# Will this change to a Trainium2 kernel pass its check?

The kernel runs 3 model parts in a row (bertl, mixerl, mpt1b) on the 8 cores of one Trainium2 chip. It is written with Tile and Bass and kept as a source tree under src/, which a build step joins into one file. The check builds it, runs it in the instruction-level simulator with the race detector on, and compares the outputs with a reference. The source before the change passes.

## The change

~~~diff
--- a/src/mpt1b/fold.py
+++ b/src/mpt1b/fold.py
@@ -2,13 +2,13 @@
 from src.common.weave import Done, Idle, Need, Step
 ALU = mybir.AluOpType
 def lane(k):
-    yield Need("mix1_sent")
+    yield Need("max1")
     g, each = k["g_p"], 4
     for j in range(8):
         w, v = k[f"w_pup{j // each}"][:, j % each, :], k[f"w_pup{2 + j // each}"][:, j % each, :]
         yield Idle("v")
-        k.nc.scalar.mul(v, v, g[:, 8 + j : 9 + j])
+        k.nc.vector.tensor_scalar(out=v, in0=v, scalar1=g[:, 8 + j : 9 + j], scalar2=None, op0=ALU.mult)
         k.nc.vector.scalar_tensor_tensor(out=w, in0=w, scalar=g[:, j : j + 1], in1=v, op0=ALU.mult, op1=ALU.add)
-        yield Step(v=1.2, s=1.2, slack=1.2)
+        yield Step(v=1.6, slack=1.6)
     yield Done("w_pup")
 
~~~

## Review

The change replaces the wait on "mix1_sent" in lane of src/mpt1b/fold.py by a wait on "max1" and moves the multiply from the scalar to the vector engine. Which lines of src/ set or wait on max1, mix1_sent, g_p and w_pup?

~~~text
$ grep -rnE 'mix1_sent|max1|g_p\b|w_pup' src
src/mpt1b/mlp.py:11:    yield Need("w_pup")
src/mpt1b/mlp.py:13:    w_up, w_down = Parts(k, "w_pup", 2, K_STEPS), Parts(k, "w_pdown", 4, HIDDEN_TILES)
src/mpt1b/plan.py:4:    **{f"w_pup{n}": Buf((128, 4, 1024), "load", "end" if n < 2 else "chan") for n in range(4)},
src/mpt1b/fold.py:5:    yield Need("mix1_sent")
src/mpt1b/fold.py:6:    g, each = k["g_p"], 4
src/mpt1b/fold.py:8:        w, v = k[f"w_pup{j // each}"][:, j % each, :], k[f"w_pup{2 + j // each}"][:, j % each, :]
src/mpt1b/fold.py:13:    yield Done("w_pup")
src/mpt1b/loads.py:10:    k.stream.add(pieces(k, "w_pup", "mpt1b_w_up"))
src/bertl/loads.py:17:    vectors |= {"b_tu": w["mixerl_b_tu0"], "g_c": w["mixerl_g_c0"], "b_c": w["mixerl_b_c0"], "b_cup": w["mixerl_b_c0up"], "g_p": w["mpt1b_g_m"]}
src/bertl/qkv.py:12:    yield Need(f"qk{seg}" if seg == 0 else "max1")
src/bertl/oproj.py:36:    yield Need("mix1_sent")
~~~

The grep showed Need("max1") in src/bertl/qkv.py line 12 and fold.py reading g_p, which src/bertl/loads.py line 17 puts among the vectors; no literal producer of max1 was printed. Where and when are the g_p columns loaded, and by which queue?

~~~text
$ cat -n src/bertl/loads.py | sed -n '1,60p'
1	from src.bertl.config import SEG_OWN
2	from src.bertl.inputs import load_first, load_rest
3	from src.common.columns import Columns
4	from src.common.rows import load_rows
5	from src.common.stream import Load, by_partition, by_rows, issue
6	from src.common.tokens import OWN, SEG_TILES, own_rows
7	def load_early(k):
8	    w, nc = k.ins, k.nc
9	    x = load_first(k)
10	    wq, wk, wv = (by_partition(k, f"w_{n}", w[f"bertl_w_{n}"]) for n in "qkv")
11	    issue(k, x[:2] + wq + x[2:4] + wk + x[4:] + wv)
12	    k.keep("columns_a", Columns(k, "a", {n: w[f"bertl_{n}"] for n in ("b_q", "b_k", "b_v")}, nc.scalar))
13	    load_rest(k)
14	def load_late(k):
15	    w, nc = k.ins, k.nc
16	    vectors = {n: w[f"bertl_{n}"] for n in ("b_up", "g_a", "b_a")}
17	    vectors |= {"b_tu": w["mixerl_b_tu0"], "g_c": w["mixerl_g_c0"], "b_c": w["mixerl_b_c0"], "b_cup": w["mixerl_b_c0up"], "g_p": w["mpt1b_g_m"]}
18	    k.keep("columns_b", Columns(k, "b", vectors, nc.gpsimd))
19	    issue(k, by_rows(k, "w_o", w["bertl_w_o"], 2))
20	    pid = nc.gpsimd.partition_id()
21	    for seg in range(2):
22	        t = k.keep(f"x_own{seg}", k.buf("x_own", seg))
23	        rows = [Load(t[n * OWN : (n + 1) * OWN, :], own_rows(w["bertl_x"], tile, pid)) for n, tile in enumerate(SEG_TILES[seg])]
24	        issue(k, rows + [Load(t[SEG_OWN : SEG_OWN + 1, :], w["bertl_b_o"][:].partition_broadcast(1))], nc.gpsimd)
25	    issue(k, by_rows(k, "w_up", w["bertl_w_up"]) + by_rows(k, "w_down", w["bertl_w_down"]))
26	def load_rows_late(k):
27	    w = k.ins
28	    load_rows(k, {"row_bd": w["bertl_b_down"]}, 1)
29	    load_rows(k, {"row_gm": w["bertl_g_m"], "row_bm": w["bertl_b_m"]})
~~~

The grep of names showed no literal Done for max1 or mix1_sent, so these names are likely built from format strings. Which lines of src/ contain Done or Need, and which of them can produce max1 and mix1_sent?

~~~text
$ grep -rnE 'Done\(|Need\(|_sent' src
src/mpt1b/norm.py:7:    yield Need("y1_crit")
src/mpt1b/norm.py:16:    yield Done("n3_sent")
src/mpt1b/norm.py:17:    yield Done("n3", 2.3, 2.8)
src/mpt1b/mlp.py:10:    yield Need("n3")
src/mpt1b/mlp.py:11:    yield Need("w_pup")
src/mpt1b/mlp.py:29:        yield Done(f"p{c}", 2.6, 1.5)
src/mpt1b/mlp.py:32:        yield Need(f"p{c}")
src/mpt1b/fold.py:5:    yield Need("mix1_sent")
src/mpt1b/fold.py:13:    yield Done("w_pup")
src/bertl/norm_m.py:14:    yield Need("x1c2")
src/bertl/norm_m.py:15:    yield Need("first_done")
src/bertl/norm_m.py:20:        yield Need(f"b_first{n}")
src/bertl/norm_m.py:25:    yield Need("b_rest0")
src/bertl/norm_m.py:31:    yield Need("n3_sent")
src/bertl/norm_m.py:34:    yield Done("y0_rest")
src/bertl/ffn.py:18:    return Done(f"b_{which}{n}", 2.6 if which == "first" else 6.0, 1.45 * (z - a))
src/bertl/ffn.py:22:        yield Need(f"x1_{n}")
src/bertl/ffn.py:33:    yield Done("first_done")
src/bertl/ffn.py:36:    yield Need("x1_3")
src/bertl/ffn.py:37:    yield Need("b_first2")
src/bertl/ffn.py:44:    yield Need("m_crit_sent")
src/bertl/ffn.py:46:    yield Done("b_rest_sent")
src/bertl/scores.py:7:    yield Need(f"qk{seg}")
src/bertl/scores.py:21:    yield Done(f"max{seg}", 0.1)
src/bertl/softmax.py:9:        yield Need(f"max{seg}")
src/bertl/softmax.py:14:        yield Need(f"v{seg}")
src/bertl/softmax.py:19:        yield Done(f"mix{seg}_sent")
src/bertl/softmax.py:20:        yield Done(f"mix{seg}", 3.0, 1.7)
src/bertl/qkv.py:12:    yield Need(f"qk{seg}" if seg == 0 else "max1")
src/bertl/qkv.py:16:    yield Done(f"v{seg}", 0.2)
src/bertl/qkv.py:19:        yield Done("columns_b")
src/bertl/qkv.py:40:    yield Done(f"qk{seg}", 0.2)
src/bertl/oproj.py:20:    yield Need(f"mix{seg}")
src/bertl/oproj.py:35:    yield Need("columns_b")
src/bertl/oproj.py:36:    yield Need("mix1_sent")
src/bertl/oproj.py:47:    yield Done(f"x1_{n}", 2.6, 1.2 + width * 0.075)
src/bertl/oproj.py:52:        yield Done(f"x1c{n}", 1.5)
src/schedule.py:18:    yield Need("columns_b")
src/schedule.py:25:    y0_first = (("hx_sent", 0, 1, 2), ("hx_sent", 1, 0, 2), ("delta_sent", 2, 512, 1))
src/schedule.py:27:        yield Need(event)
(66 lines in all)
~~~

load_late hands g_p to Columns "b" on gpsimd, and the list of Done and Need lines names src/bertl/scores.py line 21 for max1, softmax.py line 19 for mix1_sent and src/bertl/qkv.py line 19 for Done("columns_b"). In qkv.py, where are the columns filled relative to Need("max1") on line 12?

~~~text
$ cat -n src/bertl/qkv.py | sed -n '1,45p'
1	from concourse import mybir
2	from src.bertl.config import HEAD, HEADS, K_STEPS, SCALE, SEG
3	from src.bertl.inputs import flip_tile
4	from src.common.mm import chain_steps
5	from src.common.tokens import SEG_TILES
6	from src.common.weave import Done, Hold, Need, Step
7	ALU, ACT = mybir.AluOpType, mybir.ActivationFunctionType
8	def lane(k):
9	    for seg in range(2):
10	        yield from queries_and_keys(k, seg)
11	def values_lane(k, seg):
12	    yield Need(f"qk{seg}" if seg == 0 else "max1")
13	    k.nc.gpsimd.memset(k.keep(f"vA{seg}", k.buf("vA", seg))[:, :, :, HEAD : HEAD + 1], 1.0)
14	    yield from values(k, seg, 0, 4)
15	    yield from values(k, seg, 4, 1)
16	    yield Done(f"v{seg}", 0.2)
17	    if seg == 1:
18	        k["columns_b"].flip()
19	        yield Done("columns_b")
20	def queries_and_keys(k, seg):
21	    tiles = SEG_TILES[seg]
22	    for n in ("qT", "kT", "qA", "kA"):
23	        k.keep(n + str(seg), k.buf(n, seg))
24	    for n in "qk":
25	        k.nc.gpsimd.memset(k[f"{n}A{seg}"][HEAD:, :, :], 0.0)
26	    k.nc.gpsimd.memset(k[f"kA{seg}"][HEAD : HEAD + 1, :, :], 1.0)
27	    for t in tiles[:4]:
28	        yield flip_tile(k, t)
29	        if seg == 0:
30	            k.warmer.emit(2)
31	    if seg == 0:
32	        k["columns_a"].flip()
33	        k.nc.vector.tensor_scalar(out=k.keep("b_q8", k.buf("b_q8")), in0=k["b_q"], scalar1=SCALE, scalar2=None, op0=ALU.mult)
34	    yield from project(k, "q", seg, 0, 512)
35	    yield from project(k, "k", seg, 0, 512)
36	    yield flip_tile(k, tiles[4])
37	    yield from project(k, "q", seg, 512, 128)
38	    yield from project(k, "k", seg, 512, 128)
39	    yield augment(k, seg)
40	    yield Done(f"qk{seg}", 0.2)
41	def project(k, which, seg, lo, n):
42	    yield Hold("misc", True)
43	    ps, at, w = k.banks.misc(), seg * SEG + lo, k[f"w_{which}"]
44	    yield from chain_steps(k, ps[:, :n], [(w[:, j, :], k["xT"][:, j, at : at + n]) for j in range(K_STEPS)], n, 2 if n > 256 else 8)
45	    bias, scale = (k["b_q8"], SCALE) if which == "q" else (k["b_k"], 1.0)
~~~

The loads lines show g_p as one of the vectors of Columns "b", whose class is imported from src/common/columns.py. When does k["g_p"] come into being there, at the load or in a later step?

~~~text
$ cat -n src/common/columns.py | sed -n '1,50p'
1	from concourse import mybir
2	from src.common.stream import Load, issue
3	class Columns:
4	    def __init__(self, k, group, vectors, engine):
5	        self.k, self.raw, self.cols, self.at = k, k.buf(f"rows_{group}"), k.buf(f"cols_{group}"), 0
6	        loads = []
7	        for name, v in vectors.items():
8	            n = v.shape[0] // 128
9	            k.keep(name, self.cols[:, self.at : self.at + n])
10	            loads.append(Load(self.raw[self.at : self.at + n, :], v.rearrange("(j p) -> j p", p=128)))
11	            self.at += n
12	        issue(k, loads, engine)
13	    def flip(self):
14	        k, n = self.k, self.at
15	        ps = k.banks.single((128, 1024), mybir.dt.bfloat16)
16	        k.nc.tensor.transpose(ps[:, :n], self.raw[:n, :], k.consts.eye[:n, :n])
17	        k.nc.vector.tensor_copy(out=self.cols[:, :n], in_=ps[:, :n])
~~~

The list of Done and Need lines puts mix1_sent at src/bertl/softmax.py line 19, behind Need of v on line 14. Does that chain order the old fold lane behind whatever qkv.py does for segment 1?

~~~text
$ cat -n src/bertl/softmax.py | sed -n '1,40p'
1	from concourse import mybir
2	from src.bertl.config import HEAD, HEADS, SEG
3	from src.bertl.mix import send
4	from src.common.weave import Done, Hold, Need, Step
5	ALU, ACT = mybir.AluOpType, mybir.ActivationFunctionType
6	HALF = SEG // 2
7	def lane(k):
8	    for seg in range(2):
9	        yield Need(f"max{seg}")
10	        pT = [k.buf("pT", h) for h in range(HEADS)]
11	        for h in range(HEADS):
12	            for r in range(5):
13	                yield exponentials(k, seg, h, r, pT[h])
14	        yield Need(f"v{seg}")
15	        mix = k.keep(f"mix{seg}", k.buf("mix", seg))
16	        for tiles in ((0, 3), (3, 5)):
17	            yield from weigh(k, seg, *tiles, pT, mix)
18	        send(k, seg)
19	        yield Done(f"mix{seg}_sent")
20	        yield Done(f"mix{seg}", 3.0, 1.7)
21	def exponentials(k, seg, h, r, pT):
22	    nc, qA, kA, ps = k.nc, k[f"qA{seg}"], k[f"kA{seg}"], k.banks.pair()
23	    for c in range(2):
24	        nc.tensor.matmul(ps[:, c, :HALF], lhsT=kA[:, h, r * 128 : (r + 1) * 128], rhs=qA[:, h, c * HALF : (c + 1) * HALF], start=True, stop=True)
25	    nc.scalar.activation(out=pT[:, r, :].rearrange("p (c t) -> p c t", c=2), in_=ps[:, :, :HALF], func=ACT.Exp)
26	    return Step(pe=0.35, s=0.7, slack=0.9)
27	def weigh(k, seg, a, z, pT, mix):
28	    yield Hold("misc", True)
29	    nc, vA, n = k.nc, k[f"vA{seg}"], z - a
30	    ps, rsum = k.banks.misc((128, 3, HEADS, HEAD + 1)), k.turn("rsum")
31	    for t in range(a, z):
32	        for h in range(HEADS):
33	            for r in range(5):
34	                nc.tensor.matmul(ps[:, t - a, h, :], lhsT=pT[h][:, r, t * 128 : (t + 1) * 128], rhs=vA[:, r, h, :], start=r == 0, stop=r == 4)
35	        yield Step(pe=0.37)
36	    nc.vector.reciprocal(out=rsum[:, :n, :], in_=ps[:, :n, :, HEAD])
37	    nc.vector.tensor_tensor(out=mix[:, a:z, :, :], in0=ps[:, :n, :, :HEAD], in1=rsum[:, :n, :].unsqueeze(3).broadcast_to([128, n, HEADS, HEAD]), op=ALU.mult)
38	    yield Step(v=0.2 + n * 0.15)
39	    yield Hold("misc", False)
~~~

The list of Done and Need lines shows src/schedule.py line 18 waiting for columns_b, but no line that starts the lanes. In which order are the lanes listed there, and does the fold lane stand before or after the qkv lane?

~~~text
$ cat -n src/schedule.py | sed -n '1,75p'
1	from concourse import mybir
2	from src.bertl import ffn as bffn, loads as bloads, norm_m, oproj, qkv, scores, softmax
3	from src.common.outputs import gather_out
4	from src.common.warm import Warmer
5	from src.common.weave import Done, Idle, Need, Weaver
6	from src.mixerl import channel_ffn, channel_norm, fold, loads as mloads, token_mix, token_norm
7	from src.mpt1b import fold as pfold, loads as ploads, mlp, norm as pnorm
8	ENGINES = {mybir.EngineType.PE, mybir.EngineType.Activation, mybir.EngineType.DVE, mybir.EngineType.SP}
9	def spine(k):
10	    yield from norm_m.first(k)
11	    yield from token_norm.lane(k)
12	    yield from token_mix.lane(k)
13	    yield from channel_norm.lane(k)
14	def tail(k):
15	    yield from channel_ffn.finish(k, "crit")
16	    yield from pnorm.lane(k)
17	def side_work(k):
18	    yield Need("columns_b")
19	    yield Idle("v")
20	    yield mloads.prepare(k)
21	    yield Idle("v")
22	    yield fold.fold(k)
23	def outputs(k):
24	    y0, y1 = k.outs[0], k.outs[1]
25	    y0_first = (("hx_sent", 0, 1, 2), ("hx_sent", 1, 0, 2), ("delta_sent", 2, 512, 1))
26	    for event, n, row, step in y0_first:
27	        yield Need(event)
28	        gather_out(k, k.buf(f"y0_all_first{n}"), k["y0_first"][32 * n : 32 * n + 32, :], y0, ((2, row, step),))
29	        yield Done("y0_out", 0, 2.9)
30	    yield Need("n3_sent")
31	    yield Need("m_rest_sent")
32	    yield Need("y0_rest")
33	    gather_out(k, k.buf("y0_all_rest"), k["y0_rest"], y0, ((4, 768, 1),))
34	    gather_out(k, k.buf("y1_all_crit"), k["y1_crit"], y1, ((2, 1, 2),))
35	    yield Done("y0_rest_out", 0, 8.5)
36	    yield Need("y1_rest")
37	    gather_out(k, k.buf("y1_all_rest"), k["y1_rest"][32:, :], y1, ((2, 0, 2), (2, 512, 1)))
38	    yield Done("y1_out", 0, 5.7)
39	def run(k):
40	    with k.tc.manual_schedule(engines=ENGINES):
41	        bloads.load_early(k)
42	        k.warmer = Warmer(k)
43	        k.warmer.emit(9)
44	        bloads.load_late(k)
45	        mloads.load_up(k)
46	        ploads.load_up(k)
47	        bloads.load_rows_late(k)
48	        mloads.load_rest(k)
49	        Weaver(k.warmer).run([
50	            spine(k), tail(k), norm_m.rest(k), channel_ffn.finish(k, "rest"), outputs(k), mlp.finish(k),
51	            oproj.lane(k, 0), softmax.lane(k), scores.lane(k, 0), scores.lane(k, 1), oproj.lane(k, 1),
52	            channel_ffn.lane(k, "crit"), channel_norm.residual(k), side_work(k), pfold.lane(k), bffn.lane_first(k),
53	            qkv.lane(k), qkv.values_lane(k, 0), qkv.values_lane(k, 1), bffn.lane_rest(k), channel_ffn.lane(k, "rest"), mlp.lane(k),
54	        ])
~~~

fold.py imports Done, Idle, Need and Step from src/common/weave.py, so the order of emission is decided there. Which lines of that file define how a ready lane is picked, how Done times an event and what Idle does?

~~~text
$ grep -rnE '.*' src/common/weave.py
1:from typing import NamedTuple
2:COLUMNS = 1900.0
3:TINY = 0.065
4:class Step(NamedTuple):
5:    pe: float = 0.0
6:    v: float = 0.0
7:    s: float = 0.0
8:    slack: float = 0.0
9:    lag: float = 0.0
10:class Need(NamedTuple):
11:    event: str
12:class Done(NamedTuple):
13:    event: str
14:    lag: float = 0.0
15:    net: float = 0.0
16:class Idle(NamedTuple):
17:    engine: str
18:class Hold(NamedTuple):
19:    kind: str
20:    on: bool
21:def mm(n, columns):
22:    return n * max(columns / COLUMNS, TINY)
23:class Lane:
24:    def __init__(self, work):
25:        self.work, self.ready, self.need, self.last = work, 0.0, None, 0.0
26:class Weaver:
27:    def __init__(self, idle, begin=4.5, warm=17.0, slow=1.6):
28:        self.now, self.clock, self.events, self.net = begin, {"v": begin, "s": begin}, {}, 0.0
29:        self.warm, self.slow, self.idle, self.held = warm, slow, idle, set()
30:    def start(self, lane):
31:        if lane.need is None:
32:            return lane.ready
33:        if isinstance(lane.need, Hold):
34:            return None if lane.need.on and lane.need.kind in self.held else lane.ready
35:        if isinstance(lane.need, Idle):
36:            return max(lane.ready, self.clock[lane.need.engine])
37:        at = self.events.get(lane.need.event)
38:        return None if at is None else max(lane.ready, at)
39:    def step(self, lane):
40:        if isinstance(lane.need, Hold):
(74 lines in all)
~~~

qkv.py lines 17-19 emit the columns_b flip after values for segment 1, columns.py line 17 writes cols_b on vector, and softmax.py line 14 needs v1 before mix1_sent; the fold lane stands before values_lane in schedule.py. The weave.py lines printed stop at line 40: how does the weaver choose between a lane with Idle("v") and the values lane?

~~~text
$ cat -n src/common/weave.py | sed -n '39,74p'
39	    def step(self, lane):
40	        if isinstance(lane.need, Hold):
41	            (self.held.add if lane.need.on else self.held.discard)(lane.need.kind)
42	        lane.need = None
43	        try:
44	            op = next(lane.work)
45	        except StopIteration:
46	            return False
47	        if isinstance(op, (Need, Idle, Hold)):
48	            lane.need = op
49	        elif isinstance(op, Done):
50	            at = max(self.now, lane.last)
51	            if op.net:
52	                at = self.net = max(self.net, at) + op.net
53	            self.events[op.event] = at + op.lag
54	        else:
55	            self.now += op.pe * (self.slow if self.now < self.warm else 1.0)
56	            lane.last = self.now
57	            for e, cost in (("v", op.v), ("s", op.s)):
58	                if cost:
59	                    self.clock[e] = max(self.clock[e], self.now) + cost
60	                    lane.last = max(lane.last, self.clock[e])
61	            lane.ready = max(self.now, lane.last - op.slack) + op.lag
62	        return True
63	    def run(self, works):
64	        lanes = [Lane(w) for w in works]
65	        while lanes:
66	            starts = [(self.start(x), x) for x in lanes]
67	            lane = next((x for at, x in starts if at is not None and at <= self.now), None)
68	            if lane is None:
69	                known = [at for at, _ in starts if at is not None]
70	                assert known, f"lanes wait for {[x.need for x in lanes]}"
71	                self.idle.fill(self.now, min(known))
72	                self.now = min(known)
73	            elif not self.step(lane):
74	                lanes.remove(lane)
~~~

columns.py line 5 takes cols_b from k.buf, plan.py line 4 places w_pup from the phase "load". Two hazards hang on this: a read of cols_b ahead of its writer, and a vector wait for a w_pup load held back by another tile. Which lines define the cols and rows buffers, the phases and the buf function?

~~~text
$ grep -rnE 'cols_|rows_b|rows_\{|"load",|def buf|def keep|class Buf|class Plan|PHASES|\.tile\(|def pieces|stream\.add' src
src/mpt1b/plan.py:4:    **{f"w_pup{n}": Buf((128, 4, 1024), "load", "end" if n < 2 else "chan") for n in range(4)},
src/mpt1b/loads.py:2:def pieces(k, name, weight):
src/mpt1b/loads.py:10:    k.stream.add(pieces(k, "w_pup", "mpt1b_w_up"))
src/bertl/plan.py:6:    "x0": Buf((128, 5, 1024), "load", "proj"),
src/bertl/plan.py:7:    "x1": Buf((128, 5, 1024), "load", "proj"),
src/bertl/plan.py:8:    "xT": Buf((128, 8, 2 * SEG), "load", "proj"),
src/bertl/plan.py:9:    "zeros": Buf((128, 512), "load", "end"),
src/bertl/plan.py:10:    "w_q": Buf((128, 8, 128), "load", "proj"),
src/bertl/plan.py:11:    "w_k": Buf((128, 8, 128), "load", "proj"),
src/bertl/plan.py:12:    "w_v": Buf((128, 8, 128), "load", "proj"),
src/bertl/plan.py:13:    "rows_a": Buf((16, 128), "load", "proj"),
src/bertl/plan.py:14:    "rows_b": Buf((96, 128), "load", "proj"),
src/bertl/plan.py:15:    "cols_a": Buf((128, 16), "load", "end", F32),
src/bertl/plan.py:16:    "cols_b": Buf((128, 96), "load", "end", F32),
src/bertl/plan.py:17:    "b_q8": Buf((128, 1), "load", "proj", F32),
src/bertl/plan.py:29:    "mixR": Buf((SEG_OWN, 8, 128), "load", "ffn", slots=2),
src/bertl/plan.py:31:    "w_o": Buf((128, 8, 1024), "load", "ffn"),
src/bertl/plan.py:32:    "x_own": Buf((SEG_OWN + 1, 1024), "load", "ffn", slots=2),
src/bertl/plan.py:38:    "w_up": Buf((128, 8, 512), "load", "chan"),
src/bertl/plan.py:39:    "w_down": Buf((128, 4, 1024), "load", "chan"),
src/bertl/plan.py:40:    "row_bd": Buf((1, 1024), "load", "p.up"),
src/bertl/plan.py:53:    "row_gm": Buf((128, 1024), "load", "p.up"),
src/bertl/plan.py:54:    "row_bm": Buf((128, 1024), "load", "p.up"),
src/common/arena.py:7:class Buf:
src/common/arena.py:45:        return self.pool.tile(list(b.shape), b.dtype, offset=self.at[name] + slot * b.slot_bytes, name=f"{name}_{self.made}")
src/common/banks.py:9:        return self.pairs.tile([128, 2, 512], F32, tag="pair", name="pair")
src/common/banks.py:11:        return self.singles.tile(list(shape), dtype, tag="single", name="single")
src/common/banks.py:13:        return self.rest.tile(list(shape), dtype, tag="misc", name="misc")
src/common/rows.py:5:        k.stream.add([Load(t[:parts, :], v[:].partition_broadcast(parts), t)])
src/common/columns.py:5:        self.k, self.raw, self.cols, self.at = k, k.buf(f"rows_{group}"), k.buf(f"cols_{group}"), 0
src/common/program.py:21:    def keep(self, name, tile):
src/common/program.py:24:    def buf(self, name, slot=0):
src/common/program.py:25:        return self.arena.tile(name, slot)
src/common/program.py:30:        return self.arena.tile(name, self.count(name) % self.arena.buffers[name].slots)
src/plan.py:6:MOMENTS = ("load", "proj", "att", "oproj", "ffn", "ffn5", "norm", "tok", "chan", "mffn", "p.up", "p.down", "end")
src/plan.py:8:    "eye": Buf((128, 128), "load", "end"),
src/plan.py:9:    "picks": Buf((128, 2 * WIDE), "load", "end"),
src/plan.py:10:    "ones": Buf((1, 128), "load", "end"),
src/plan.py:11:    "eye_ones": Buf((81, 80), "load", "end"),
src/plan.py:12:    "minus_half": Buf((128, 1), "load", "end", F32),
(58 lines in all)
~~~

A read of cols_b emitted ahead of the tensor_copy in columns.py line 17 could be refused by the build or only seen when it runs. Which lines of the library deal with reads of memory that is not yet written?

~~~text
$ grep -rnE '[Uu]ninit|[Uu]nwritten|never written|not written|before (it is |being )?(written|write)|read.before.write|without (a )?(writer|write)|no writer' lib/concourse
(library or docs, not printed)
~~~

The weaver takes the first startable lane, and the fold lane precedes values_lane; plan.py line 16 gives cols_b the whole span load to end. In the library grep, bass_interp_rust.pyi line 462 says that reading unwritten bytes raises while the simulator's check for it is on, as it is by default. Do the pages in docs/ say whether Tile refuses such a read at build, or lets it through?

~~~text
$ grep -rnE '[Uu]ninit|[Uu]nwritten|never (been )?written|not (yet )?written|before (it|they|its|the) .{0,30}writ|no (earlier |prior )?writ|program order|manual_schedule' docs
(library or docs, not printed)
~~~

The docs lines printed do not say whether the build refuses an unwritten read; page 02-tile.md line 184 says that listed engines keep the written order in a manual region, and that Tile adds data waits. DVE is listed in schedule.py line 8. Two points stay open: the exact vector clock while the values run, and w_pup load timing. Does the check report a read of cols_b ahead of its writer?

## Verdict

1. The change lets src/mpt1b/fold.py start at max1 instead of mix1_sent, and moves the multiply to the vector engine.
2. g_p is a slice of cols_b (src/bertl/loads.py lines 17-18, src/common/columns.py line 9). The DMA fills rows_b; columns.py lines 16-17 transpose it and copy it to cols_b on vector. qkv.py lines 17-19 call this flip after values for segment 1.
3. Before: mix1_sent (softmax.py line 19) follows Need v1 (line 14). qkv.py line 16 sets v1 and reaches the flip without a yielded step after it, but the event carries a lag of 0.2 and weigh follows, so the flip was likely emitted first.
4. Now: values_lane for segment 1 waits for the same max1. schedule.py lines 50-53 put pfold.lane ahead of it, and weave.py line 67 takes the first startable lane. Idle("v") and startable lanes listed ahead of it, such as softmax.lane, can delay fold; values has several steps and a Hold to pass before the flip. Fold likely emits its first reads of g_p before the copy.
5. DVE keeps written order, so those reads run before the copy, and no wait can repair that. cols_b is unwritten then: bad read. A build refusal is less likely; the docs lines do not exclude it.
6. Still open: scores.py's vector load, which could delay fold, and the w_pup load's queue, which could block vector. Both weigh less.

Forecast: bad read.

## The check

~~~text
tile_stack_bertl_mixerl_mpt1b.py: 48 modules, 1284 lines
E   concourse.bass_interp.WorkerFailure: Worker process crashed during simulation: 1 (exit code 1), 2 (exit code 1), 3 (exit code 1), 4 (exit code 1), 5 (exit code 1), 6 (exit code 1), 7 (exit code 1), 8 (exit code 1)
E   Worker 1 raised RuntimeError: Attempt to read data for sbuf tensor cols_b_16_156 (id: 21) accessed memory that's uninitialized [len(self.mem_ids) = 165]
E   caused by RuntimeError: in instruction I-863: OpDebugInfo(OpDebugInfoData { op_name: None, tensorizer_id: None, filename: Some("tile_stack_bertl_mixerl_mpt1b.py"), lineno: Some(1127), bass_funcname: Some("mpt1b_fold__lane"), kernel_name: Some("test_tile_stack_bertl_mixerl_mpt1b:timed_kernel"), 
E   (The other workers' errors are in this exception's `raised`, and on stderr.)
1 failed
~~~

## Finding the cause

The check reports a bad read of cols_b_16_156 in mpt1b_fold__lane, instruction I-863, on all eight workers. Which instruction does check.log show at that place, the scalar multiply on vector or the accumulate?

~~~text
$ grep -rnE 'fold|I-863|cols_b|lineno' check.log
17:RuntimeError: in instruction I-863: OpDebugInfo(OpDebugInfoData { op_name: None, tensorizer_id: None, filename: Some("tile_stack_bertl_mixerl_mpt1b.py"), lineno: Some(1127), bass_funcname: Some("mpt1b_fold__lane"), kernel_name: Some("test_tile_stack_bertl_mixerl_mpt1b:timed_kernel"
33:RuntimeError: Attempt to read data for sbuf tensor cols_b_16_156 (id: 21) accessed memory that's uninitialized [len(self.mem_ids) = 165]
35:RuntimeError: in instruction I-863: OpDebugInfo(OpDebugInfoData { op_name: None, tensorizer_id: None, filename: Some("tile_stack_bertl_mixerl_mpt1b.py"), lineno: Some(1127), bass_funcname: Some("mpt1b_fold__lane"), kernel_name: Some("test_tile_stack_bertl_mixerl_mpt1b:timed_kernel"
51:RuntimeError: Attempt to read data for sbuf tensor cols_b_16_156 (id: 21) accessed memory that's uninitialized [len(self.mem_ids) = 165]
53:RuntimeError: in instruction I-863: OpDebugInfo(OpDebugInfoData { op_name: None, tensorizer_id: None, filename: Some("tile_stack_bertl_mixerl_mpt1b.py"), lineno: Some(1127), bass_funcname: Some("mpt1b_fold__lane"), kernel_name: Some("test_tile_stack_bertl_mixerl_mpt1b:timed_kernel"
69:RuntimeError: Attempt to read data for sbuf tensor cols_b_16_156 (id: 21) accessed memory that's uninitialized [len(self.mem_ids) = 165]
71:RuntimeError: in instruction I-863: OpDebugInfo(OpDebugInfoData { op_name: None, tensorizer_id: None, filename: Some("tile_stack_bertl_mixerl_mpt1b.py"), lineno: Some(1127), bass_funcname: Some("mpt1b_fold__lane"), kernel_name: Some("test_tile_stack_bertl_mixerl_mpt1b:timed_kernel"
87:RuntimeError: Attempt to read data for sbuf tensor cols_b_16_156 (id: 21) accessed memory that's uninitialized [len(self.mem_ids) = 165]
89:RuntimeError: in instruction I-863: OpDebugInfo(OpDebugInfoData { op_name: None, tensorizer_id: None, filename: Some("tile_stack_bertl_mixerl_mpt1b.py"), lineno: Some(1127), bass_funcname: Some("mpt1b_fold__lane"), kernel_name: Some("test_tile_stack_bertl_mixerl_mpt1b:timed_kernel"
105:RuntimeError: Attempt to read data for sbuf tensor cols_b_16_156 (id: 21) accessed memory that's uninitialized [len(self.mem_ids) = 165]
107:RuntimeError: in instruction I-863: OpDebugInfo(OpDebugInfoData { op_name: None, tensorizer_id: None, filename: Some("tile_stack_bertl_mixerl_mpt1b.py"), lineno: Some(1127), bass_funcname: Some("mpt1b_fold__lane"), kernel_name: Some("test_tile_stack_bertl_mixerl_mpt1b:timed_kernel
123:RuntimeError: Attempt to read data for sbuf tensor cols_b_16_156 (id: 21) accessed memory that's uninitialized [len(self.mem_ids) = 165]
[cut]
~~~

The failing read is in the fold lane, whose w_pup operands come from src/mpt1b/loads.py through k.stream, a load that a fix must not overtake either. How does the stream in src/common/stream.py issue these loads, and can it hold one back behind other work?

~~~text
$ cat -n src/common/stream.py | sed -n '1,60p'
1	from itertools import groupby
2	from src.common.order import wait_for
3	class Load:
4	    def __init__(self, out, in_, tile=None):
5	        self.out, self.in_, self.tile = out, in_, out if tile is None else tile
6	def issue(k, loads, engine=None):
7	    for x in loads:
8	        (engine or k.nc.sync).dma_start(out=x.out, in_=x.in_)
9	class Stream:
10	    def __init__(self, k, ring=3):
11	        self.k, self.queue, self.n = k, [], 0
12	        self.ring = [k.tc.alloc_semaphore(f"stream{x}") for x in range(ring)]
13	    def add(self, loads, after=None):
14	        for tile, group in groupby(loads, key=lambda x: id(x.tile)):
15	            self.section(list(group), after)
16	    def section(self, loads, after):
17	        k, tile, turns = self.k, loads[0].tile, {}
18	        done = {}
19	        with k.tc.tile_critical(name=f"load{self.n}", done=done) as section:
20	            for x in loads:
21	                landed = self.ring[self.n % len(self.ring)]
22	                self.n += 1
23	                if landed in turns:
24	                    k.nc.sync.wait_ge(landed, 16 * turns[landed])
25	                turns[landed] = turns.get(landed, 0) + 1
26	                k.nc.sync.dma_start(out=x.out, in_=x.in_).then_inc(landed, 16)
27	            done.update({(sem, 16 * n): [tile] for sem, n in turns.items()})
28	        if after is not None:
29	            wait_for(k, section, after, "the links have room then")
30	    def put_off(self, loads):
31	        self.queue += loads
32	    def catch_up(self, n, after):
33	        self.add(self.queue[:n], after)
34	        del self.queue[:n]
35	def by_partition(k, name, weight):
36	    t = k.keep(name, k.buf(name))
37	    return [Load(t, weight.rearrange("(p j) n -> p j n", p=128))]
38	def by_rows(k, name, weight, parts=1, slot=0):
39	    t = k.keep(name, k.buf(name, slot))
40	    view = weight.rearrange("(j p) n -> p j n", p=128)
41	    n = view.shape[1]
42	    step = n // parts
43	    return [Load(t[:, a : a + step, :], view[:, a : a + step, :], t) for a in range(0, n, step)]
~~~

The error names mpt1b_fold__lane, and the one hunk of the diff begins at line 2. What does the whole of src/mpt1b/fold.py hold now, with the exact lines that a patch would replace?

~~~text
$ cat -n src/mpt1b/fold.py | sed -n '1,20p'
1	from concourse import mybir
2	from src.common.weave import Done, Idle, Need, Step
3	ALU = mybir.AluOpType
4	def lane(k):
5	    yield Need("max1")
6	    g, each = k["g_p"], 4
7	    for j in range(8):
8	        w, v = k[f"w_pup{j // each}"][:, j % each, :], k[f"w_pup{2 + j // each}"][:, j % each, :]
9	        yield Idle("v")
10	        k.nc.vector.tensor_scalar(out=v, in0=v, scalar1=g[:, 8 + j : 9 + j], scalar2=None, op0=ALU.mult)
11	        k.nc.vector.scalar_tensor_tensor(out=w, in0=w, scalar=g[:, j : j + 1], in1=v, op0=ALU.mult, op1=ALU.add)
12	        yield Step(v=1.6, slack=1.6)
13	    yield Done("w_pup")
~~~

src/bertl/scores.py line 21 sets max1 by Done with a lag of 0.1, which opened the fold lane in the changed kernel. What vector work does that lane put on the weaver's clock before max1?

~~~text
$ cat -n src/bertl/scores.py | sed -n '1,30p'
1	from concourse import mybir
2	from src.bertl.config import HEAD, HEADS, SEG
3	from src.common.weave import Done, Need, Step
4	ALU, AXIS = mybir.AluOpType, mybir.AxisListType
5	HALF = SEG // 2
6	def lane(k, seg):
7	    yield Need(f"qk{seg}")
8	    mx, mx1, negm = k.buf("mx", seg), k.buf("mx1", seg), k.buf("negm", seg)
9	    for t in range(5):
10	        for r in range(2):
11	            yield tile_max(k, seg, mx, t, r)
12	    k.nc.vector.tensor_tensor(out=mx1, in0=mx[:, :, :, 0], in1=mx[:, :, :, 1], op=ALU.max)
13	    k.nc.vector.tensor_scalar(out=negm, in0=mx1, scalar1=-1.0, scalar2=None, op0=ALU.mult)
14	    yield Step(v=0.3)
15	    for h in range(HEADS):
16	        ps = k.banks.misc((128, SEG), mybir.dt.bfloat16)
17	        for t in range(5):
18	            k.nc.tensor.transpose(ps[HEAD : HEAD + 1, t * 128 : (t + 1) * 128], negm[:, t, h : h + 1], k.consts.eye)
19	        k.nc.scalar.copy(out=k[f"qA{seg}"][HEAD : HEAD + 1, h, :], in_=ps[HEAD : HEAD + 1, :])
20	        yield Step(pe=0.35, s=0.75, slack=0.7)
21	    yield Done(f"max{seg}", 0.1)
22	def tile_max(k, seg, mx, t, r):
23	    nc, qT, kT = k.nc, k[f"qT{seg}"], k[f"kT{seg}"]
24	    banks = [k.banks.single() for _ in range(HEADS)]
25	    for h, ps in enumerate(banks):
26	        rows = slice(h * HEAD, (h + 1) * HEAD)
27	        nc.tensor.matmul(ps[:, :HALF], lhsT=qT[rows, t * 128 : (t + 1) * 128], rhs=kT[rows, r * HALF : (r + 1) * HALF], start=True, stop=True)
28	    for h, ps in enumerate(banks):
29	        nc.vector.tensor_reduce(out=mx[:, t, h, r : r + 1], in_=ps[:, :HALF], axis=AXIS.X, op=ALU.max)
30	    return Step(pe=0.35, v=0.9, slack=0.75)
~~~

check.log shows cols_b_16_156 in mpt1b_fold__lane, line 1127 of the joined file; the lines printed do not say which of the lane's two vector instructions that is. stream.py lines 28-29 call wait_for on a section of loads if after is given. Does src/mpt1b/loads.py give the w_pup load such a wait, which could hold vector behind it once fold starts earlier?

~~~text
$ cat -n src/mpt1b/loads.py | sed -n '1,25p'
1	from src.common.stream import Load
2	def pieces(k, name, weight):
3	    view = k.ins[weight].rearrange("(j p) n -> p j n", p=128)
4	    steps, n, loads = view.shape[1] // 4, view.shape[2], []
5	    for x in range(4):
6	        t = k.keep(f"{name}{x}", k.buf(f"{name}{x}"))
7	        loads += [Load(t[:, j, a : a + 1024], view[:, x * steps + j, a : a + 1024], t) for j in range(steps) for a in range(0, n, 1024)]
8	    return loads
9	def load_up(k):
10	    k.stream.add(pieces(k, "w_pup", "mpt1b_w_up"))
11	def put_off_down(k):
12	    k.stream.put_off(pieces(k, "w_pdown", "mpt1b_w_down"))
13	class Parts:
14	    def __init__(self, k, name, n, steps):
15	        self.parts, self.each = [k[f"{name}{x}"] for x in range(n)], steps // n
16	    def __getitem__(self, at):
17	        p, j, cols = at
18	        return self.parts[j // self.each][p, j % self.each, cols]
~~~

schedule.py lines 41-48 emit load_up of the mixerl loads ahead of the mpt1b ones, on the same sync queue by stream.py line 26. Which lines of src/mixerl/loads.py stand ahead of w_pup, and do they wait on anything that vector produces later?

~~~text
$ grep -rnE '.*' src/mixerl/loads.py
1:from concourse import mybir
2:from src.common.rows import load_rows
3:from src.common.stream import Load, by_rows
4:from src.common.tokens import OWN, tile_rows
5:from src.common.weave import Step
6:def load_up(k):
7:    raw, vec = k.keep("td_raw", k.buf("td_raw")), k.ins["mixerl_b_td0"]
8:    k.stream.add([Load(raw[:, :256], vec[:512].rearrange("(r q) -> r q", r=2), raw), Load(raw[:, 256:], vec[512:].rearrange("(r q) -> r q", r=2), raw)])
9:    k.stream.add(by_rows(k, "w_cup", k.ins["mixerl_w_c0up"], 4))
10:def load_rest(k):
11:    w = k.ins
12:    tu = k.keep("w_tu", k.buf("w_tu"))
13:    view = w["mixerl_w_tu0"]
14:    k.stream.add([Load(tu[i * OWN : (i + 1) * OWN, :, :], tile_rows(view, i).rearrange("(r q) d -> q r d", q=OWN), tu) for i in range(6)])
15:    k.stream.add(by_rows(k, "w_td", w["mixerl_w_td0"], 4))
16:    load_rows(k, {f"row_{r}": w[f"mixerl_{v}"] for r, v in (("gt", "g_t0"), ("bt", "b_t0"), ("bcd", "b_c0down"))})
17:    k.stream.add(by_rows(k, "w_cdown", w["mixerl_w_c0down"], 4))
18:def prepare(k):
19:    nc, raw = k.nc, k["td_raw"]
20:    ps = k.banks.misc((128, 6), mybir.dt.bfloat16)
21:    for at, cols in ((0, slice(1, 256, 2)), (2, slice(0, 255, 2)), (4, slice(256, 384))):
22:        nc.tensor.transpose(ps[:, at : at + 2], raw[:, cols], k.consts.eye[:2, :2])
23:    nc.vector.tensor_copy(out=k.keep("b_td", k.buf("b_td")), in_=ps)
24:    return Step(pe=0.3, v=0.2)
~~~

src/mpt1b/plan.py line 4 gives w_pup the phase load, so its memory has no tenant earlier in that list. Does src/common/arena.py place other tiles on those bytes before the w_pup span ends?

~~~text
$ cat -n src/common/arena.py | sed -n '1,50p'
1	from dataclasses import dataclass
2	from concourse import mybir
3	BF16, F32 = mybir.dt.bfloat16, mybir.dt.float32
4	ALIGN = 32
5	LIMIT = 206 * 1024
6	@dataclass(frozen=True)
7	class Buf:
8	    shape: tuple
9	    first: str
10	    last: str
11	    dtype: object = BF16
12	    slots: int = 1
13	    @property
14	    def slot_bytes(self):
15	        n = 2 if self.dtype == BF16 else 4
16	        for d in self.shape[1:]:
17	            n *= d
18	        return -(-n // ALIGN) * ALIGN
19	def place(buffers, moments, limit=LIMIT):
20	    when = {m: i for i, m in enumerate(moments)}
21	    span = {n: (when[b.first], when[b.last]) for n, b in buffers.items()}
22	    size = {n: b.slot_bytes * b.slots for n, b in buffers.items()}
23	    placed = {}
24	    for n in sorted(buffers, key=lambda n: (-(span[n][1] - span[n][0]), -size[n], n)):
25	        a, z = span[n]
26	        assert a <= z, f"{n} ends before it begins"
27	        taken = sorted((o, o + size[m]) for m, o in placed.items() if span[m][0] <= z and a <= span[m][1])
28	        at = 0
29	        for lo, hi in taken:
30	            if at + size[n] <= lo:
31	                break
32	            at = max(at, hi)
33	        assert at + size[n] <= limit, f"no room for {n}: {size[n]} bytes at {at}"
34	        placed[n] = at
35	    return placed
36	class Arena:
37	    def __init__(self, k, buffers, moments):
38	        self.buffers, self.at = buffers, place(buffers, moments)
39	        self.pool = k.stack.enter_context(k.tc.sbuf_pool(name="arena", bufs=1))
40	        self.made = 0
41	    def tile(self, name, slot=0):
42	        b = self.buffers[name]
43	        assert 0 <= slot < b.slots, (name, slot)
44	        self.made += 1
45	        return self.pool.tile(list(b.shape), b.dtype, offset=self.at[name] + slot * b.slot_bytes, name=f"{name}_{self.made}")
~~~

The loads show that w_pup is given no after in src/mpt1b/loads.py line 10, and likewise the td_raw and w_cup loads ahead of it in load_up, so no after holds it back, though stream.py line 24 lets sync wait for an earlier load of the same section; arena.py shares bytes only outside the moment spans. The cause is the order of columns_b and fold. Does a wait on columns_b, which qkv.py line 19 sets right after the flip, cure it?

The message names cols_b_16_156, read in mpt1b_fold__lane while uninitialized. g_p is a slice of cols_b (src/bertl/loads.py lines 17-18, columns.py line 9), and the copy in columns.py line 17 fills it when flip is called, in qkv.py line 18, after values for segment 1. Both values_lane and the fold lane waited for max1; the fold lane stands earlier in schedule.py lines 49-54, and weave.py line 67 takes the first lane that can start. The failing read was therefore emitted before the flip, and Tile had no earlier write to wait for. The changed line is Need("max1") in place of Need("mix1_sent"), which comes after Need("v1") in softmax.py line 14. Need("columns_b") names the write itself and leaves the multiply on vector.

~~~diff
--- a/src/mpt1b/fold.py
+++ b/src/mpt1b/fold.py
@@ -2,7 +2,7 @@
 from src.common.weave import Done, Idle, Need, Step
 ALU = mybir.AluOpType
 def lane(k):
-    yield Need("max1")
+    yield Need("columns_b")
     g, each = k["g_p"], 4
     for j in range(8):
         w, v = k[f"w_pup{j // each}"][:, j % each, :], k[f"w_pup{2 + j // each}"][:, j % each, :]
~~~

The check should pass: the fold lane is emitted after the flip, so Tile sees the write of cols_b before the reads of g_p. The w_pup loads stand earlier and carry their own waits. A wrong order elsewhere, caused by the shifted vector clock, is unlikely.

~~~text
tile_stack_bertl_mixerl_mpt1b.py: 48 modules, 1284 lines
Relative error of output 0 in the simulator: 3.813e-03
Relative error of output 1 in the simulator: 5.069e-03
Relative error of output 2 in the simulator: 5.803e-03
1 passed
~~~

## Why

src/mpt1b/fold.py reads g_p, a slice of the tile cols_b, which the copy in src/common/columns.py line 17 fills when Columns.flip is called. For segment 1, values_lane waits for max1, goes through its values and then calls that flip in src/bertl/qkv.py line 18. With Need("max1") the fold lane could start at the same event; src/schedule.py lists it earlier, and the weaver takes the first lane that can start. The run stopped in mpt1b_fold__lane on uninitialized cols_b_16_156. Replacing that Need alone by Need("columns_b"), with the multiply kept on vector, passed. In these runs the fold lane failed when it waited for max1, set before the flip of cols_b, and held when it waited for columns_b, set right after it; with mix1_sent, before the change, it held too.

Read before the verdict: src/bertl/loads.py:1-60, src/bertl/qkv.py:1-45, src/common/columns.py:1-50, src/bertl/softmax.py:1-40, src/schedule.py:1-75, src/common/weave.py:39-74.
